# Will this change to a Trainium2 kernel pass its check?

The kernel runs 4 model parts in a row (falcon, t5enc, olmo, t5dec) on the 8 cores of one Trainium2 chip. It is written with Tile and Bass and kept as a source tree under src/, which a build step joins into one file. The check builds it, runs it in the instruction-level simulator with the race detector on, and compares the outputs with a reference. The source before the change passes.

## The change

~~~diff
--- a/src/falcon/down.py
+++ b/src/falcon/down.py
@@ -5,62 +5,48 @@
 from src.common.planner import Later, act_us, dve_us, mm_us
 from src.common.routes import ALL_ENGINES, NEAR_ENGINES, lanes_to_rank0, to_distance
 from src.falcon.config import DC, KF, NS
-def _down_order(s):
-    if s < NS - 1:
-        return [(i, 0, DC) for i in (1, 2, 3, 0)]
-    others = lambda lo, n: [(i, lo, n) for i in (1, 2, 3)]
-    own = [(0, lo, P) for lo in range(0, DC, P)]
-    return [*others(0, 256), own[0], *others(256, 128), *others(384, 128), *own[1:]]
 def plan_down(k, s):
-    rest = k.tile(f"rest{s}", [P, DC], F32, key="rest", plus=s * 2 * KB)
+    rest = k.rest[s] = k.tile(f"rest{s}", [P, DC], F32, key="rest", plus=s * 2 * KB)
     sum_base = lambda: k.nc.vector.tensor_tensor(rest[:], k.x2[s][:], k.b_down[:], ALU.add)
-    base = k.op(f"down{s}.base", {"dve": (0.6, k.scoped(f"down{s}", sum_base))}, [k.hid_ready[s][0]], 50 + s)
-    got, done = {c: base for c in range(0, DC, P)}, []
-    for n, (i, lo, width) in enumerate(_down_order(s)):
-        bank, cut, columns = ("acc", "s0", "acc", "s1")[n % 4], slice(lo, lo + width), range(lo, lo + width, P)
-        if s == NS - 1 and not i:
-            bank = "pv" if lo < 2 * P else "acc"
-        so_far = {got[c] for c in columns}
-        if i:
-            got.update(dict.fromkeys(columns, _plan_other(k, s, i, cut, bank, rest, so_far)))
-        else:
-            done.append((lo, width, _plan_own(k, s, cut, bank, rest, so_far)))
-    return done
-def _matmuls(k, s, i, cut, acc, f0, count):
-    pairs = ((k.hid[s][:, f, :], k.w_down[i][f // 4][:, f % 4, cut]) for f in range(f0, f0 + count))
-    return accumulate(k.nc, acc.opened()[:, : cut.stop - cut.start], pairs, start=f0 == 0, stop=f0 + count == KF)
-def _plan_own(k, s, cut, bank, rest, so_far):
-    name, width = f"down{s}.0.{cut.start}", cut.stop - cut.start
+    got = k.op(f"down{s}.base", {"dve": (0.6, k.scoped(f"down{s}", sum_base))}, [k.hid_ready[s][0]], 50 + s)
+    for i, bank in ((1, "acc"), (2, "s0"), (3, "acc")):
+        k.summed, k.sent = _plan_other(k, s, i, bank)
+        if s < NS - 1:
+            add = k.scoped(f"down{s}", lambda i=i: _add(k, s, i, rest[:]))
+            got = k.op(f"down{s}.{i}.add", {"dve": (dve_us(DC), add)}, [k.sent, got], 50 + s)
+    return _plan_own(k, s, got)
+def _add(k, s, i, out):
+    return k.nc.vector.tensor_tensor(out, k.rest[s][:], k.recv[s][:, i - 1, :], ALU.add)
+def _matmuls(k, s, i, acc, f0, count):
+    pairs = ((k.hid[s][:, f, :], k.w_down[i][f // 4][:, f % 4, :]) for f in range(f0, f0 + count))
+    return accumulate(k.nc, acc.opened()[:], pairs, start=f0 == 0, stop=f0 + count == KF)
+def _plan_own(k, s, got):
+    tag, bank = f"down{s}", "s1"
     acc = Later(lambda: k.tagged(bank, (P, DC), name="down"))
     steps = []
     for f0 in range(0, KF, 4):
         needs = [k.hid_ready[s][f0 // 4], k.ready_down[0][f0 // 4]]
-        steps.append((f0, mm_us(width, 4), lambda f0=f0: _matmuls(k, s, 0, cut, acc, f0, 4), needs))
-    first, prev = k.chain(name, f"down{s}", bank, steps, 50 + s)
-    final = lambda: k.nc.vector.tensor_tensor(k.final[s][:, cut], acc[:, :width], rest[:, cut], ALU.add)
-    cost = 0.1 + dve_us(width)
-    return k.op(f"{name}.final", {"dve": (cost, k.scoped(f"down{s}", final))}, [prev, *so_far], 5, closes=[first])
-def _plan_other(k, s, i, cut, bank, rest, so_far):
-    tag, lo, width = f"down{s}", cut.start, cut.stop - cut.start
+        steps.append((f0, mm_us(DC, 4), lambda f0=f0: _matmuls(k, s, 0, acc, f0, 4), needs))
+    first, prev = k.chain(f"{tag}.0", tag, bank, steps, 50 + s)
+    out = (k.final[s] if s < NS - 1 else k.rest[s])[:]
+    final = lambda: k.nc.vector.tensor_tensor(out, acc[:], k.rest[s][:], ALU.add)
+    return k.op(f"{tag}.final", {"dve": (0.1 + dve_us(DC), k.scoped(tag, final))}, [prev, got], 5, closes=[first])
+def _plan_other(k, s, i, bank):
+    tag = f"down{s}"
     acc = Later(lambda: k.tagged(bank, (P, DC), name="down"))
-    part = k.tile(f"part{s}_{i}_{lo}", [P, width], key="part", plus=((3 * s + i - 1) * DC + lo) * 2)
+    part = k.tile(f"part{s}_{i}", [P, DC], key="part", plus=(3 * s + i - 1) * DC * 2)
     def section():
         acc.open()
         done = {("act", 1): [part, acc[:]], ("pe", 1): [k.hid[s], *k.w_down[i]]}
         with k.relay.section(f"{tag}_{i}", done) as relay:
-            relay.step("pe", _matmuls(k, s, i, cut, acc, 0, KF))
+            relay.step("pe", _matmuls(k, s, i, acc, 0, KF))
             relay.wait(k.nc.scalar, "pe", 1)
-            relay.step("act", k.nc.scalar.copy(part[:], acc[:, :width]))
+            relay.step("act", k.nc.scalar.copy(part[:], acc[:]))
     deps = [*k.hid_ready[s], *k.ready_down[i]]
-    pe = k.op(f"{tag}.{i}.{lo}", {"pe": (mm_us(width, KF), k.scoped(tag, section))}, deps, 50 + s, opens=bank)
-    copied = k.op(f"{tag}.{i}.{lo}.copy", {"act": (act_us(width), lambda: None)}, [pe], 9, closes=[pe])
-    k.summed, k.sent = pe, _to_distance(k, s, i, cut, part, copied)
-    add = lambda: k.nc.vector.tensor_tensor(rest[:, cut], rest[:, cut], k.recv[s][:, i - 1, cut], ALU.add)
-    return k.op(f"{tag}.{i}.{lo}.add", {"dve": (dve_us(width), k.scoped(tag, add))}, [k.sent, *so_far], 50 + s)
-def _to_distance(k, s, i, cut, part, copied):
-    name, engines = f"part{s}_{i}_{cut.start}", ALL_ENGINES if i == 1 else NEAR_ENGINES
-    dst = k.recv[s][:, i - 1, cut]
-    return k.exchange(name, to_distance(name, engines, i, part[:], dst), "down", [dst], [copied], 8, 3.0)
+    pe = k.op(f"{tag}.{i}", {"pe": (mm_us(DC, KF), k.scoped(tag, section))}, deps, 50 + s, opens=bank)
+    copied = k.op(f"{tag}.{i}.copy", {"act": (act_us(DC), lambda: None)}, [pe], 9, closes=[pe])
+    name, engines, dst = f"part{s}_{i}", ALL_ENGINES if i == 1 else NEAR_ENGINES, k.recv[s][:, i - 1, :]
+    return pe, k.exchange(name, to_distance(name, engines, i, part[:], dst), "down", [dst], [copied], 8, 3.0)
 def plan_rows_to_all(k, s, ready, summed, sent):
     nc, tag = k.nc, f"rows{s}"
     turned = Later(lambda: k.tagged("st", (P, DC // P, P), BF16, name="rows_t"))
@@ -84,28 +70,29 @@
     q = k.op(f"{tag}.squares", {"act": (act_us(DC), k.scoped(tag, squares))}, [ready], 8)
     o = k.op(f"{tag}.out", {"dve": (0.7, k.scoped(tag, out))}, [t, q], 5, closes=[t])
     a = k.send(tag, send, [o, sent], 5, 12.0)
-    places = {0: k.final[s][:].unsqueeze(1), **{r: t[:] for r, t in k.natural[s].items()}}
-    _to_rank0(k, s, slice(0, DC), [ready, a], places)
-def _to_rank0(k, s, cut, deps, places):
-    name, width = f"natural{s}.{cut.start}", cut.stop - cut.start
-    runs = sorted(places)
-    def place(rank):
-        first = max(r for r in runs if r <= rank)
-        return places[first][:, rank - first, cut]
-    def send():
-        sets, piece = {name: range(1, 8)}, (k.final[s][:, cut], place)
-        to_rank0(k.ex, sets, [piece], own=False, lanes=lanes_to_rank0(small=width <= P), group="rows")
+    b = k.send(f"gather{s}", lambda: _send_rows(k, s), [ready, a], 5, 4.0)
+    k.op(f"store{s}", {"sp": (0.5, k.scoped(f"store{s}", lambda: _store_rows(k, s)))}, [b], 60)
+def _place(k, s, rank):
+    first = max(r for r in k.natural[s] if r <= rank)
+    return k.natural[s][first][:, rank - first, :]
+def _send_rows(k, s):
+    pieces = [(k.final[s][:], lambda rank: _place(k, s, rank))]
+    to_rank0(k.ex, {f"natural{s}": range(1, 8)}, pieces, own=False, lanes=lanes_to_rank0(small=False), group="rows")
+def _store_rows(k, s):
     pairs = []
-    for first in runs:
-        end = first + places[first].shape[1]
+    for first, places in {**k.natural[s], 0: k.final[s][:].unsqueeze(1)}.items():
+        end = first + places.shape[1]
         for lo, hi in ((first, min(end, 4)), (max(first, 4), end)):
             if lo < hi:
                 rows = slice((2 * s + lo // 4) * P, (2 * s + lo // 4 + 1) * P)
                 dst = k.prog.outs[0][rows, :].rearrange("p (c n) -> p c n", n=DC)
-                pairs.append((dst[:, lo % 4 : lo % 4 + hi - lo, cut], places[first][:, lo - first : hi - first, cut]))
-    arrived = k.send(f"gather{s}.{cut.start}", send, deps, 5, 4.0)
-    emit = k.scoped(f"store{s}", lambda: store_rows(k.tc, pairs))
-    k.op(f"store{s}.{cut.start}", {"sp": (0.5, emit)}, [arrived], 60)
-def plan_last_rows(k, s, lo, width, ready):
-    _to_rank0(k, s, slice(lo, lo + width), [ready], {0: k.rows[:]})
+                pairs.append((dst[:, lo % 4 : lo % 4 + hi - lo, :], places[:, lo - first : hi - first, :]))
+    store_rows(k.tc, pairs)
+def last_rows(k):
+    s = NS - 1
+    for i in (1, 2, 3):
+        _add(k, s, i, (k.final[s] if i == 3 else k.rest[s])[:])
+    _send_rows(k, s)
+    _store_rows(k, s)
+    k.ex.settle_all()
 
--- a/src/falcon/plan.py
+++ b/src/falcon/plan.py
@@ -11,10 +11,14 @@
     x=92, xn=100, h=108, w_qkv=124, v=148, ka=153, qa=161, pt=169, mix=181, junk=182,
     w_up2=92, w_up3=108,
     w_down1=124, w_down2=140, recv=156, part=168, rest=181,
-    nat0=81, nat1=116, nat2=76, nat2_6=123, nat2_7=180,
+    final0=76, final1=77, final2=78, final3=63,
+    nat0=84, nat1=116, nat2=79, nat2_6=123, nat2_7=180, nat3=56,
 )
 BANKS = dict(acc=(0, 1), s0=(2,), s1=(3,), st=(4,), pv=(6, 7))
 def plan():
     fixed = {name: at * KB for name, at in SBUF.items()}
-    return Plan({**fixed, "rows": X_AT["t5enc"]}, [(189 * KB, 204 * KB), (91 * KB, 92 * KB)])
+    fixed["rows"] = X_AT["t5enc"]
+    for s in range(3):
+        fixed |= {f"sum_cols{s}": 91 * KB + 64 * s, f"sum_rows{s}": 91 * KB + 256 + 64 * s, f"sums{s}": 91 * KB + 512 + 32 * s}
+    return Plan(fixed, [(189 * KB, 204 * KB)])
 
--- a/src/falcon/stages.py
+++ b/src/falcon/stages.py
@@ -3,7 +3,7 @@
 from src.common.planner import Planned
 from src.falcon.attention import plan_attention, plan_exchange_mix
 from src.falcon.config import DC, NB, NS
-from src.falcon.down import plan_down, plan_last_rows, plan_rows_to_all
+from src.falcon.down import plan_down, plan_rows_to_all
 from src.falcon.mlp import plan_load_w_down, plan_load_w_up, plan_up
 from src.falcon.oproj import plan_ln2, plan_loads_o, plan_o_proj
 from src.falcon.plan import BANKS, plan
@@ -48,32 +48,28 @@
     k.planner.run()
     k.ex.settle_all()
 def down_and_rows(k, guest, landing_sums):
-    k.rows = k.tile("rows3", [P, 8, DC], key="rows", plus=3 * 8 * KB)
-    k.final = [k.tile(f"final{s}", [P, DC], key="mix_src", plus=s * KB) for s in range(NS - 1)]
-    k.final.append(k.rows[:, 0, :])
+    k.final = [k.tile(f"final{s}", [P, DC]) for s in range(NS)]
     k.turned = [k.tile(f"turned{s}", [P, DC]) for s in range(NS - 1)]
     k.sums = [k.tile(f"sums{s}", [P, 1], F32) for s in range(NS - 1)]
     k.sum_cols, k.sum_rows = ([k.tile(f"sum_{name}{s}", [P, 32]) for s in range(NS - 1)] for name in ("cols", "rows"))
     for cols in k.sum_cols:
         k.nc.gpsimd.memset(cols[:], 0.0)
-    k.landing_sums = landing_sums()
+    k.landing_sums, k.rest = landing_sums(), {}
     k.xT = [k.tile(f"xT{s}", [P, 8, DC], key="rows", plus=s * 8 * KB) for s in range(NS - 1)]
-    counts = ((("nat0", 1, 7),), (("nat1", 1, 7),), (("nat2", 1, 5), ("nat2_6", 6, 1), ("nat2_7", 7, 1)))
-    k.natural = [{first: k.tile(name, [P, n, DC]) for name, first, n in slot} for slot in counts]
+    places = {"nat0": (0, 1, 7), "nat1": (1, 1, 7), "nat2": (2, 1, 5), "nat2_6": (2, 6, 1), "nat2_7": (2, 7, 1), "nat3": (3, 1, 7)}
+    k.natural = [{} for _ in range(NS)]
+    for name, (s, first, n) in places.items():
+        k.natural[s][first] = k.tile(name, [P, n, DC])
     k.recv = [k.tile(f"recv{s}", [P, 3, DC], key="recv", plus=s * 3 * KB) for s in range(NS)]
-    k.ex.open(33, [*k.recv, k.rows, *k.xT, *k.landing_sums, *(t for slot in k.natural for t in slot.values())])
-    behind_slot = guest(k, k.up_read[NS - 1][3])
-    done = {}
+    k.ex.open(24, [*k.recv, *k.xT, *k.landing_sums, *(t for slot in k.natural for t in slot.values())])
+    behind_slot, ready = guest(k, k.up_read[NS - 1][3]), {}
     for s in range(NS):
-        for lo, width, done[s] in plan_down(k, s):
-            if s < NS - 1:
-                behind_slot(s, done[s])
-            else:
-                plan_last_rows(k, s, lo, width, done[s])
+        ready[s] = plan_down(k, s)
+        if s < NS - 1:
+            behind_slot(s, ready[s])
         if s:
-            plan_rows_to_all(k, s - 1, done[s - 1], k.summed, k.sent)
+            plan_rows_to_all(k, s - 1, ready[s - 1], k.summed, k.sent)
     k.planner.run()
-    k.ex.settle_all()
     tiles = (k.xT[i // 2][:, block(i % 2, 4), :] for i in range(6))
     k.prog.next_x = NextX([t.rearrange("p c (b t) -> p (c b) t", t=P) for t in tiles], sums=k.landing_sums)
 
--- a/src/schedule.py
+++ b/src/schedule.py
@@ -1,5 +1,6 @@
 from functools import partial
 from src.common.program import program
+from src.falcon import down as falcon_down
 from src.falcon import stages as falcon
 from src.olmo import stages as olmo
 from src.t5dec import stages as t5dec
@@ -8,7 +9,7 @@
 STAGES = (
     ("falcon", falcon.up_to_hidden),
     ("falcon", falcon.down_and_rows, ("t5enc", t5enc.plan_early), ("t5enc", t5enc.landing_sums)),
-    ("t5enc", t5enc.start),
+    ("t5enc", t5enc.start, ("falcon", falcon_down.last_rows)),
     ("t5enc", t5enc.attention),
     ("t5enc", t5enc.hidden, ("olmo", olmo.load_half), ("t5dec", t5dec.load_source)),
     ("olmo", olmo.early),
--- a/src/t5enc/plan.py
+++ b/src/t5enc/plan.py
@@ -42,7 +42,8 @@
             fixed[name], at = at, at + size
     fixed |= {"g_a": 204 * KB, "g_rows": 205 * KB - 256 - 128, "own": X_AT["olmo own"]}
     fixed |= {f"ssq_in{n}": SSQ + 512 * n for n in range(3)}
-    rest = [(204 * KB + 32, 204 * KB + 896 - 256), (184 * KB, 189 * KB), (90 * KB, 92 * KB)]
+    fixed |= {"sumc0": 124 * KB, "sumc1": 124 * KB + 512, "g_m": 139 * KB}
+    rest = [(204 * KB + 32, 204 * KB + 896 - 256), (184 * KB, 187 * KB), (90 * KB, 92 * KB)]
     return Plan(fixed, [(189 * KB, SSQ), (SSQ + 2 * KB, 204 * KB), *rest], BANKS)
 def plan_first_loads(e, host, after):
     nc, rows = e.nc, e.tile("g_rows", [KD, P])
@@ -69,7 +70,7 @@
     return gain
 def weight(e, which, k, cols):
     return e.w_k[k // 8][:, k % 8, cols] if which == "w_k" else {"w_q": e.w_q, "w_v": e.w_v}[which][:, k, cols]
-def rest_loads(e):
+def load_bias(e):
     ins = e.ins
     strip = lambda h: bass.AP(ins["pos_bias"], h * NB, [[1, P], [1, STRIP]])
     loads = e.filled_parts("strip", HEADS, [P, STRIP], strip, "strips")
@@ -77,6 +78,8 @@
     e.g_m = e.tile("g_m", [P, 2])
     with e.nc.allow_non_contiguous_dma(reason="256 gains, 2 per partition"):
         e.stream.load([*loads, Load(e.g_m, ins["g_m"][:].rearrange("(m p) -> p m", p=P))])
+def rest_loads(e):
+    ins = e.ins
     rows = ins["w_o"][:, :].rearrange("(r p j) n -> p r j n", p=P, j=2)
     loads = [e.filled("w_o", [P, KD, CW], rows, lambda t: t[:].rearrange("p (r j) n -> p r j n", j=2))]
     halves = lambda key, k, n, name: e.filled_parts(
--- a/src/t5enc/stages.py
+++ b/src/t5enc/stages.py
@@ -9,7 +9,7 @@
 from src.t5enc.ffn import down, ffn_unit, ffn_up, send_hid, send_out, store_out
 from src.t5enc.oproj import ffn_columns, ffn_row, ffn_row_on_pool, ffn_stats, project_o, send_xy
 from src.t5enc.plan import (
-    RINGS, attention_tiles, early_tiles, ffn_tiles, plan, plan_first_loads, rest_loads, start_tiles,
+    RINGS, attention_tiles, early_tiles, ffn_tiles, load_bias, plan, plan_first_loads, rest_loads, start_tiles,
 )
 from src.t5enc.qkv import project_qk, project_v, row_broadcast, row_stats
 class Encoder(Layer):
@@ -39,12 +39,14 @@
     e.const.make("ones")
     nc.gpsimd.memset(e.ssq[3][:], 0.0)
     zero_one(nc, e.flip[:], [([[1, P]], 1 - P, 1)])
-def start(e):
+def start(e, last_rows):
     e.nc.scalar.preload_act_table_set("natural_log_exp_and_others")
     e.ring = e.banks(RINGS["start"])
     start_tiles(e)
+    load_bias(e)
+    run(START, start_steps(e))
+    last_rows()
     rest_loads(e)
-    run(START, start_steps(e))
     for i in range(NT):
         own_blocks(e.nc.gpsimd, e.xres[:, :, block(i)], e.xT[i], e.prog.pid(e.nc.gpsimd))
 def attention(e):
~~~

## Review

The diff moves load_bias and the START steps ahead of last_rows, pins sumc0, sumc1 and g_m at 124 KB and 139 KB in src/t5enc/plan.py, and shortens one free range to 187 KB. This look starts from that hunk: which encoder tiles are placed where, and which of them could meet the falcon tiles that last_rows still reads?

~~~text
$ cat -n src/t5enc/plan.py | sed -n '1,80p'
1	from concourse import bass
2	from src.common.arena import X_AT, Plan
3	from src.common.config import ALU, BF16, CW, D, F32, KB, KD, P, block
4	from src.common.planner import Later, dve_us
5	from src.common.stream import Load, by_blocks
6	from src.t5enc.config import (
7	    DH, FC, HEADS, NB, NF, NT, N_HID, N_NEXT, N_PB, N_PT, N_SEND, N_SN, N_XY, SSQ_GROUPS, STRIP, T,
8	)
9	SBUF = dict(
10	    w_g=0,
11	    strips=20,
12	    w_u=56,
13	    w_o=76, qt=84, kt=87,
14	    w_k=92, w_q=100, w_v=108,
15	    w_d=164,
16	)
17	MIX = 92 * KB
18	HID = (116 * KB, 126 * KB, 92 * KB, 102 * KB)
19	XYRAW = 136 * KB
20	SSQ = 189 * KB + 1344
21	SN = X_AT["olmo"]
22	PB = SN + N_SN * T * 4
23	PT = PB + N_PB * T * 2
24	BANKS = dict(pt=(0, 1), o=2, s=(4, 6))
25	RINGS = dict(start=(5, 2, 4, 3, 0, 1, 6, 7), attention=(3,), hand_over=(4, 5, 6, 7, 3), ffn=range(8))
26	def plan():
27	    fixed = {name: at * KB for name, at in SBUF.items()}
28	    for i in range(6):
29	        fixed |= {f"xy{i}": X_AT["t5enc"] + 4 * KB * i, f"mix{i}": MIX + 4 * KB * i, f"rows{i}": SN + 4 * KB * i}
30	        fixed[f"hid_all{i}"] = HID[i % N_HID]
31	    fixed |= {f"sn{n}": SN + T * 4 * n for n in range(N_SN)}
32	    fixed |= {f"pb{n}": PB + T * 2 * n for n in range(N_PB)}
33	    fixed |= {f"pt{n}": PT + T * 2 * n for n in range(N_PT)}
34	    fixed["xyraw"] = XYRAW
35	    at = 20 * KB
36	    for names, size in (
37	        (("gu0", "gu1", "gu2"), 4 * P), (("gl0", "gl1", "gl2"), 2 * P), (("rb2_0", "rb2_1"), 4 * P),
38	        (("hid0", "hid1", "hid2"), 10 * P), (("sst0", "sst1"), 512),
39	        ([f"outp{n}" for n in range(NT)], 2 * CW),
40	    ):
41	        for name in names:
42	            fixed[name], at = at, at + size
43	    fixed |= {"g_a": 204 * KB, "g_rows": 205 * KB - 256 - 128, "own": X_AT["olmo own"]}
44	    fixed |= {f"ssq_in{n}": SSQ + 512 * n for n in range(3)}
45	    rest = [(204 * KB + 32, 204 * KB + 896 - 256), (184 * KB, 189 * KB), (90 * KB, 92 * KB)]
46	    return Plan(fixed, [(189 * KB, SSQ), (SSQ + 2 * KB, 204 * KB), *rest], BANKS)
47	def plan_first_loads(e, host, after):
48	    nc, rows = e.nc, e.tile("g_rows", [KD, P])
49	    halves = e.filled_parts("w_k", 2, [P, 8, CW], lambda n: by_blocks(e.ins["w_k"][block(n, D // 2), :]), "w_k")
50	    w_q, w_v = (e.filled(name, [P, KD, CW], by_blocks(e.ins[name])) for name in ("w_q", "w_v"))
51	    e.w_k, e.w_q, e.w_v, e.g_a = [one.tile for one in halves], w_q.tile, w_v.tile, e.tile("g_a", [P, KD])
52	    emit = lambda: e.stream.soft(rows[:], e.ins["g_a"][:].rearrange("(k p) -> k p", p=P))
53	    loaded = host.op("t5enc.g_rows", {"pool": (1.0, emit)}, [after], 54, lag=16.0)
54	    turned = Later(lambda: host.tagged("st", (P, KD), BF16, name="gains_t"))
55	    turn = lambda: nc.tensor.transpose(turned.open()[:], rows[:], e.const.ident[0:KD, 0:KD])
56	    t = host.op("t5enc.turn_gains", {"pe": (0.1, turn)}, [loaded], 49, opens="st")
57	    copy = lambda: nc.vector.tensor_copy(e.g_a[:], turned[:])
58	    gains = host.op("t5enc.gains", {"dve": (0.1, copy)}, [t], 5, closes=[t])
59	    def gained(w, k, lo, n):
60	        by = e.g_a[:, k : k + n].unsqueeze(2).broadcast_to([P, n, CW])
61	        return lambda: nc.vector.tensor_tensor(w[:, lo : lo + n, :], w[:, lo : lo + n, :], by, ALU.mult)
62	    weights = ((("w_k", 0.5, halves[0], 0), ("w_k", 0.5, halves[1], 8)), (("w_q", 1.0, w_q, 0), ("w_v", 1.0, w_v, 0)))
63	    ready = {(n, k): host.load(f"t5enc.{n}{k}", size, [one], [after], prio=55) for n, size, one, k in sum(weights, ())}
64	    def gain(slot, behind):
65	        for n, _, one, k in weights[slot - 1] if slot else ():
66	            for lo in range(0, one.tile.shape[1], 2):
67	                ways = {"dve": (dve_us(2 * CW), gained(one.tile, k + lo, lo, 2))}
68	                host.op(f"t5enc.{n}{k + lo}.gained", ways, [ready[n, k], gains, behind], 95)
69	    return gain
70	def weight(e, which, k, cols):
71	    return e.w_k[k // 8][:, k % 8, cols] if which == "w_k" else {"w_q": e.w_q, "w_v": e.w_v}[which][:, k, cols]
72	def rest_loads(e):
73	    ins = e.ins
74	    strip = lambda h: bass.AP(ins["pos_bias"], h * NB, [[1, P], [1, STRIP]])
75	    loads = e.filled_parts("strip", HEADS, [P, STRIP], strip, "strips")
76	    e.bias = [one.tile for one in loads]
77	    e.g_m = e.tile("g_m", [P, 2])
78	    with e.nc.allow_non_contiguous_dma(reason="256 gains, 2 per partition"):
79	        e.stream.load([*loads, Load(e.g_m, ins["g_m"][:].rearrange("(m p) -> p m", p=P))])
80	    rows = ins["w_o"][:, :].rearrange("(r p j) n -> p r j n", p=P, j=2)
~~~

Those lines place strips at 20 KB, w_u at 56, w_o at 76, qt at 84, kt at 87, w_k at 92, w_d at 164; the tile lists of start_tiles and early_tiles were not shown, so the meeting question stays open. This look follows rest_loads past line 80: which start tiles exist, of what size, and which other loads follow?

~~~text
$ cat -n src/t5enc/plan.py | sed -n '80,150p'
80	    rows = ins["w_o"][:, :].rearrange("(r p j) n -> p r j n", p=P, j=2)
81	    loads = [e.filled("w_o", [P, KD, CW], rows, lambda t: t[:].rearrange("p (r j) n -> p r j n", j=2))]
82	    halves = lambda key, k, n, name: e.filled_parts(
83	        key, 2, [P, k, n], lambda half: by_blocks(ins[name][block(half, k * P), :]), key
84	    )
85	    w_g, w_u, w_d = halves("w_g", 8, FC, "w_gate"), halves("w_u", 8, FC, "w_up"), halves("w_d", 4 * NF, CW, "w_down")
86	    e.stream.load([*loads, w_g[0], w_u[0], w_g[1], w_u[1], *w_d])
87	    e.w_o = loads[0].tile
88	    e.w_g, e.w_u, e.w_d = ([one.tile for one in w] for w in (w_g, w_u, w_d))
89	def early_tiles(e):
90	    t = lambda name, shape, dtype=BF16: e.tile(name, [P, *shape], dtype)
91	    e.v, e.ssqcol, e.colf = t("v", [NT, HEADS, DH + 1]), e.tiles("ssqcol", 2, [P, 32]), t("colf", [32], F32)
92	    e.ssq.append(t("ssq_in3", [8 * 32 * len(SSQ_GROUPS[3])]))
93	    e.flip = t("flip", [P])
94	def start_tiles(e):
95	    t = lambda name, shape, dtype=BF16: e.tile(name, [P, *shape], dtype)
96	    e.xT, e.sums = e.prog.next_x.rows, e.prog.next_x.sums
97	    e.qt, e.kt = (e.tile(name, [P, 2, T]) for name in ("qt", "kt"))
98	    e.rb, e.xres = t("rb", [T], F32), t("xres", [2, T])
99	    e.mixq, e.mixt = e.tiles("mixq", 2, [P, CW]), e.tiles("mixt", 2, [P, 2 * P])
100	    e.xyp, e.sq = e.tiles("xyp", N_XY, [P, 2 * P]), e.tiles("sq", N_XY, [P, 2 * P])
101	    e.ssqrow = [t(f"ssqrow{n}", [32 * len(group)]) for n, group in enumerate(SSQ_GROUPS)]
102	    e.rowf, e.sumc = t("rowf", [32], F32), e.tiles("sumc", 2, [P, 8 * 32])
103	    e.ssx, e.rstd, e.split = t("ssx", [NT], F32), t("rstd", [NT], F32), t("split", [2 * NT])
104	    e.ssq2, e.rstd2, e.split2 = t("ssq2", [8 * NT], F32), t("rstd2", [NT], F32), t("split2", [2 * NT])
105	    e.nmax, e.rinv = t("nmax", [2 * 2 * NT], F32), t("rinv", [NT, HEADS], F32)
106	def attention_tiles(e):
107	    e.xy, e.mix = [], e.tiles("mix", 2, [P, 8, 2 * P])
108	    e.own = e.tile("own", [P, N_NEXT, CW])
109	    e.sn = e.tiles("sn", N_SN, [P, T], F32)
110	    e.pb, e.pt = e.tiles("pb", N_PB, [P, T]), e.tiles("pt", N_PT, [P, T])
111	def ffn_tiles(e):
112	    e.gu, e.gl, e.rb2 = e.tiles("gu", 3, [P, 2 * P]), e.tiles("gl", 3, [P, P]), e.tiles("rb2_", 2, [P, P], F32)
113	    e.hid, e.outp, e.sst = e.tiles("hid", N_SEND, [P, NF * P]), e.tiles("outp", NT, [P, CW]), e.tiles("sst", 2, [P, 256])
~~~

Load_bias would place strips at 20 KB and g_m; start_tiles allocates qt, kt, sumc0, sumc1 and others before last_rows; w_o, w_g, w_u and w_d follow it. The hazards are shared bytes, the exchange count 33 to 24, the moved settle_all and the DVE order. From the diff's k.ex.open and settle_all: who defines, opens and settles?

~~~text
$ grep -rnE 'settle|\.open\([0-9]|def (open|exchange|send|wait_in|expect)\b|^class |last_rows|^X_AT|^    t5enc=|^(HEADS|STRIP|NT|T|DC|NS|KF|CW|KD|D|DH|NB|KB)\b' src
src/schedule.py:26:    ("t5dec", t5dec.self_attention, *(("olmo", work) for work in (olmo.last_sums, olmo.last_scales, olmo.last_rows))),
src/common/handover.py:5:class NextX:
src/common/config.py:4:KB = 1024
src/common/config.py:8:D = 2048
src/common/config.py:9:KD = D // P
src/common/config.py:10:CW = D // N_CORES
src/common/arena.py:6:X_AT = {"t5enc": 32 * KB, "olmo": 140 * KB, "olmo own": 31 * KB, "t5dec": 128 * KB}
src/common/arena.py:12:class Plan:
src/common/arena.py:32:class Banks:
src/common/arena.py:39:class Arena:
src/common/stream.py:3:class Load:
src/common/stream.py:17:class Stream:
src/common/order.py:12:class Relay:
src/common/constants.py:13:class Constants:
src/common/exchange.py:12:class Group:
src/common/exchange.py:15:class Exchange:
src/common/exchange.py:18:    def open(self, slots, landing, alternate=False):
src/common/exchange.py:29:            self.settle_all()
src/common/exchange.py:37:            if self.over and name[0] != "settled":
src/common/exchange.py:47:            self.groups[name] = Group(self.slot(("settled", name)))
src/common/exchange.py:66:    def send(self, plan, group=None, then=None, engines=(ENG.Pool,), forget=False):
src/common/exchange.py:109:    def exchange(self, name, dst, src, pattern, group=None):
src/common/exchange.py:112:    def settle(self, name):
src/common/exchange.py:121:            self._settled(group, due[0], every)
src/common/exchange.py:124:                self._settled(group, due[rank_of(arm)], sources[rank_of(arm)])
src/common/exchange.py:125:    def _settled(self, group, count, sources):
src/common/exchange.py:128:    def settle_all(self, but=()):
src/common/exchange.py:131:                self.settle(name)
src/common/program.py:9:class Program:
src/common/program.py:31:class Layer:
src/common/planner.py:13:class Op:
src/common/planner.py:21:class Planner:
src/common/planner.py:87:class Later:
src/common/planner.py:90:    def open(self):
src/common/planner.py:97:class Planned(Layer):
src/common/planner.py:122:    def send(self, name, emit, deps, prio, lag):
src/common/planner.py:124:    def exchange(self, name, plan, group, zones, deps, prio, lag):
src/common/planner.py:129:    def settle(self, name, group, sent, us, prio):
src/common/planner.py:131:        return self.op(name, {"pool": (0.1, self.scoped(name, lambda: self.ex.settle(group)))}, [a], prio)
src/t5dec/stages.py:21:class CrossDecoder(Layer):
(79 lines in all)
~~~

The definitions are in src/common/exchange.py: open at 18, send at 66, settle at 112, settle_all at 128; X_AT puts t5enc at 32 KB. The grep output was capped after one line of src/t5dec/stages.py, so the uses in the stage files of falcon and t5enc stay open. This look follows the diff's k.ex.open and settle_all: how do slots and groups work?

~~~text
$ cat -n src/common/exchange.py | sed -n '1,80p'
1	from contextlib import ExitStack
2	import concourse.bass as bass
3	from concourse import mybir
4	from src.common.config import CHIP, ENG, N_CORES
5	from src.common.routes import ARMS, address, mask_of, rank_of
6	BY_SENDER = dict(repeat="R p f -> S p R f")
7	ROWS = dict(repeat="R p f -> S (R p) f")
8	SPREAD = dict(repeat="R (i j) f -> S (R i) (j f)", sizes={"i": 16, "j": 8})
9	TOKENS = dict(rearrange="R (S t) c -> S (t R) c")
10	TOKENS_STACKED = dict(rearrange="R (S t) c -> S (R t) c")
11	OWN_SENDS = "own sends"
12	class Group:
13	    def __init__(self, slot):
14	        self.slot, self.due, self.sources = slot, dict.fromkeys(range(N_CORES), 0), {r: [] for r in range(N_CORES)}
15	class Exchange:
16	    def __init__(self, tc):
17	        self.tc, self.cc = tc, None
18	    def open(self, slots, landing, alternate=False):
19	        self.close()
20	        self.landing, self.block = [t[:] for t in landing], ExitStack()
21	        self.cc = self.block.enter_context(
22	            self.tc.collective(
23	                replica_groups=CHIP, sems=slots, shared_outs=self.landing, alternate_barrier_sems=alternate
24	            )
25	        )
26	        self.slots, self.owed, self.groups, self.sent, self.over, self.taken = {}, {}, {}, {}, [], 0
27	    def close(self):
28	        if self.cc is not None:
29	            self.settle_all()
30	            assert self.taken == len(self.cc.sems) and not self.owed, (self.taken, list(self.owed))
31	            self.block.close()
32	            self.cc = None
33	    def land(self, *tiles):
34	        self.landing.extend(t[:] for t in tiles)
35	    def slot(self, name):
36	        if name not in self.slots:
37	            if self.over and name[0] != "settled":
38	                self.slots[name] = self.over.pop(0)
39	            else:
40	                assert self.taken < len(self.cc.sems), f"{name}: the block has {self.taken} semaphores"
41	                self.slots[name], self.taken = self.cc.sems[self.taken], self.taken + 1
42	        return self.slots[name]
43	    def reuse(self, *names):
44	        self.over += [self.slots[name] for name in names]
45	    def _group(self, name):
46	        if name not in self.groups:
47	            self.groups[name] = Group(self.slot(("settled", name)))
48	        return self.groups[name]
49	    def _owe(self, name, rank, count, aps):
50	        counts, zones = self.owed.setdefault(name, (dict.fromkeys(range(N_CORES), 0), []))
51	        counts[rank] += count
52	        zones.extend(ap for ap in aps if not any(ap is one for one in zones))
53	    def broadcast(self, name, dst, src, pattern, group=None):
54	        one = group and self._group(group)
55	        count = self.cc.remote_dma_broadcast_einops(
56	            dst, src, remote_sem=self.slot(name), local_sem=one.slot if one else None, **pattern
57	        )
58	        trigger = self.cc.last_trigger.ins
59	        self.sent.setdefault(name, []).append(trigger)
60	        self.tc.add_to_no_dep_group(OWN_SENDS, trigger)
61	        for rank in range(N_CORES):
62	            self._owe(name, rank, count, [dst])
63	            if one:
64	                one.due[rank] += self.tc.nc.gpsimd.remote_dma_broadcast_local_sem_inc
65	                one.sources[rank].append(src)
66	    def send(self, plan, group=None, then=None, engines=(ENG.Pool,), forget=False):
67	        one, seen = group and self._group(group), set()
68	        steps = {rank: plan(rank) for rank in range(N_CORES)}
69	        for rank, sends in steps.items():
70	            for name, moves in sends:
71	                self.slot(name)
72	                for lanes, _, dsts in moves:
73	                    for to, dst in dsts:
74	                        self._owe(name, to, len(lanes), [dst])
75	        for arm in self.tc.SwitchCoreId(list(engines), n=ARMS):
76	            rank = rank_of(arm)
77	            for name, moves in steps[rank]:
78	                transfers, taken = [], 0
79	                for lanes, src, dsts in moves:
80	                    mask = mask_of(lanes)
~~~

Lines 27 to 32 show that close settles everything and then asserts that the slots taken equal those opened, so the changed 24 must be exact. The settle body lies past line 80. This look follows it: what does settle wait on, which engine waits, and which tiles does the wait mark as written?

~~~text
$ cat -n src/common/exchange.py | sed -n '80,140p'
80	                    mask = mask_of(lanes)
81	                    assert not mask & taken, (name, rank, lanes)
82	                    taken |= mask
83	                    to = []
84	                    for core, dst in dsts:
85	                        rid, pnc = address(arm, core, mask)
86	                        to.append(bass.Dst(dst, rid=rid, pnc=pnc, write_sem=self.slot(name).sem))
87	                    transfers.append(bass.RemoteDMATransfer(dma_engine_mask=mask, srcs=[src], dsts=to))
88	                    if one and rank not in seen:
89	                        one.sources[rank].append(src)
90	                sent = self.cc.remote_dma_fused(transfers, local_sem=one.slot if one else None)
91	                if forget:
92	                    self.tc.declare_no_dep(sent.ins, group=OWN_SENDS, reason="no bytes in common with them")
93	                if one and rank not in seen:
94	                    one.due[rank] += taken.bit_count()
95	            seen.add(rank)
96	            if then:
97	                then(rank)
98	    def arrive(self, name, aps=None, hold=False):
99	        counts, zones = self.owed.pop(name)
100	        assert len(set(counts.values())) == 1, (name, counts)
101	        return self.cc.wait_inc(
102	            self.slot(name), counts[0], acquire=zones if aps is None else aps, block_collective=hold
103	        )
104	    def arrive_at(self, rank, name, aps):
105	        return self.cc.wait_inc(self.slot(name), self.owed[name][0][rank], acquire=aps)
106	    def forget_owed(self, names):
107	        for name in names:
108	            self.owed.pop(name, None)
109	    def exchange(self, name, dst, src, pattern, group=None):
110	        self.broadcast(name, dst, src, pattern, group)
111	        return self.arrive(name)
112	    def settle(self, name):
113	        group = self.groups[name]
114	        due, group.due = group.due, dict.fromkeys(range(N_CORES), 0)
115	        sources, group.sources = group.sources, {r: [] for r in range(N_CORES)}
116	        if len(set(due.values())) == 1:
117	            every = []
118	            for ap in (ap for r in range(N_CORES) for ap in sources[r]):
119	                if not any(ap is one for one in every):
120	                    every.append(ap)
121	            self._settled(group, due[0], every)
122	        elif any(due.values()):
123	            for arm in self.tc.SwitchCoreId([ENG.Pool], n=ARMS):
124	                self._settled(group, due[rank_of(arm)], sources[rank_of(arm)])
125	    def _settled(self, group, count, sources):
126	        if count:
127	            self.cc.wait_inc(group.slot, count, acquire_for_writing=sources, block_collective=True)
128	    def settle_all(self, but=()):
129	        for name in self.groups:
130	            if name not in but:
131	                self.settle(name)
132	    def forget(self, name, inst):
133	        for trigger in self.sent[name]:
134	            every = mybir.DependencyQuery.ANY_SYNC
135	            self.tc.declare_no_dep(inst.ins, trigger, query=every, reason="the arrivals cover this core's own block")
136	        return inst
137	    def forget_all(self, inst):
138	        self.tc.declare_no_dep(inst.ins, group=OWN_SENDS, reason="the arrivals cover this core's own block")
139	        return inst
~~~

Settle (112-127) waits only for local send counts and blocks the collective; arrivals are waited in arrive (98-103). The diff's own hunks give 12 part names and 4 natural names; the remainder of 24 is unchecked. This look follows the start hunk in src/t5enc/stages.py: do START steps open the exchange, and what do they write before last_rows?

~~~text
$ cat -n src/t5enc/stages.py | sed -n '14,93p'
14	from src.t5enc.qkv import project_qk, project_v, row_broadcast, row_stats
15	class Encoder(Layer):
16	    def __init__(self, prog):
17	        super().__init__(prog, "t5enc", plan())
18	        self.rows, self.hid_all = {}, {}
19	    def next_bank(self):
20	        return self.ring.next([P, 512], name="ring")
21	def plan_early(e, host, after):
22	    early_tiles(e)
23	    gain = plan_first_loads(e, host, after)
24	    host.op("t5enc.constants", {"dve": (0.5, lambda: constants(e))}, [after], prio=95)
25	    host.op("t5enc.late_constants", {"pool": (4.0, lambda: late_constants(e))}, [after], prio=95)
26	    return gain
27	def landing_sums(e):
28	    e.ssq = [e.tile(f"ssq_in{n}", [P, 8 * 32 * len(SSQ_GROUPS[n])]) for n in range(3)]
29	    for ssq in e.ssq:
30	        e.nc.gpsimd.memset(ssq[:], 0.0)
31	    return [ssq[:, 0 : 8 * 32] for ssq in e.ssq]
32	def constants(e):
33	    nc = e.nc
34	    for col in (*e.ssqcol, e.colf):
35	        nc.vector.memset(col[:], 0.0)
36	    nc.vector.memset(e.v[:, :, :, DH : DH + 1], 1.0)
37	def late_constants(e):
38	    nc = e.nc
39	    e.const.make("ones")
40	    nc.gpsimd.memset(e.ssq[3][:], 0.0)
41	    zero_one(nc, e.flip[:], [([[1, P]], 1 - P, 1)])
42	def start(e):
43	    e.nc.scalar.preload_act_table_set("natural_log_exp_and_others")
44	    e.ring = e.banks(RINGS["start"])
45	    start_tiles(e)
46	    rest_loads(e)
47	    run(START, start_steps(e))
48	    for i in range(NT):
49	        own_blocks(e.nc.gpsimd, e.xres[:, :, block(i)], e.xT[i], e.prog.pid(e.nc.gpsimd))
50	def attention(e):
51	    attention_tiles(e)
52	    e.ex.open(24, [*e.mix, *e.ssq, e.own])
53	    attention_banks(e)
54	    e.ring = e.banks(RINGS["attention"])
55	    e.s = [e.bank("s", [P, 1024], n=n) for n in range(2)]
56	    run(ATTENTION, attention_steps(e))
57	def hidden(e, halves, sources):
58	    attention_banks(e)
59	    ffn_tiles(e)
60	    e.steps = {**attention_steps(e), **feed_forward_steps(e), "L": halves, "E": sources}
61	    e.ring = e.banks(RINGS["hand_over"])
62	    run(HAND_OVER, e.steps)
63	    e.ring = e.banks(RINGS["ffn"])
64	    run(HIDDEN, e.steps)
65	def rows(e, next_transposes):
66	    e.prog.next_x = NextX([e.rows[i][:].rearrange("p r c -> p (r c)") for i in range(N_NEXT)], e.own)
67	    e.prog.next_x.behind = e.hid_all[NT - 1][:]
68	    run(ROWS, {**e.steps, "I": next_transposes})
69	def last_stores(e):
70	    run(LAST_STORES, e.steps)
71	def attention_banks(e):
72	    e.pt_bank, e.o_bank = [e.bank("pt", [P, 512], n=n) for n in range(2)], e.bank("o", [P, 512])
73	def start_steps(e):
74	    evacs = []
75	    return {
76	        "U": lambda s: row_stats(e, s),
77	        "R": lambda i: row_broadcast(e, e.split[:, 2 * i : 2 * i + 2], e.rb[:, block(i)]),
78	        "K": lambda i: evacs.append(project_qk(e, "w_k", i)),
79	        "E": lambda i: evacs.pop(0)(),
80	        "Q": lambda i: project_qk(e, "w_q", i)(),
81	        "V": lambda b: project_v(e, b)(),
82	    }
83	START = "K0 K1 U0 R0 E0 U1 R1 E1 K2 R2 E2 K3 R3 E3 U2 K4 R4 E4 K5 R5 E5 Q0 V0"
84	ATTENTION = """
85	    S0 Q2 S1 Q1 P0 V5 S2 V1 P1 V4 S3 V3 P2 S4 V2 P3 S5 A0 Q3 A1 N0 P4 M0 A2 P5 S6 Q4 S7 A3 N1
86	    Q5 P6 M1 S8 A4 P7 A5 S9 N2 O0 P8 A6 X0 S10 H1 A7 M2 N3 P9 S11 O1
87	"""
88	HAND_OVER = """
89	    A8 M3 A9 N4 P10 P11 X1 M4 A10 A11 F0.0 N5 O2 O3 M5
90	"""
91	HIDDEN = """
92	    F0.1 X2 F0.2 F0.3 X3 O4 O5 E0 E1 E2 X4 F0.4 L0 X5 G1 L1 G2 L2 D0 G3 L3 D1 G4 W0 G5 W1
93	"""
~~~

START (73-83) opens no exchange; attention does at line 52, after last_rows, so the settle of open still precedes it. START now runs with the falcon's last slot live. From Plan in the plan hunks, this look follows src/common/arena.py: does it look at whether an encoder tile lands on bytes of a live falcon tile such as rest, recv, nat or final?

~~~text
$ cat -n src/common/arena.py | sed -n '1,80p'
1	from concourse import mybir
2	from src.common.config import BF16, F32, KB, P
3	SBUF_BYTES = 212_480
4	BANK, BANKS = 2048, 8
5	CONST_AT = 209_792
6	X_AT = {"t5enc": 32 * KB, "olmo": 140 * KB, "olmo own": 31 * KB, "t5dec": 128 * KB}
7	def size_of(shape, dtype):
8	    size = mybir.dt.size(dtype)
9	    for n in shape[1:]:
10	        size *= n
11	    return -(-size // 32) * 32
12	class Plan:
13	    def __init__(self, fixed, small, banks=()):
14	        self.fixed, self.free, self.placed = fixed, [list(stretch) for stretch in small], {}
15	        self.banks = dict(banks)
16	        self.asked = set()
17	    def check(self):
18	        entries = {*self.fixed, *(("bank", name) for name in self.banks)}
19	        assert self.asked >= entries, entries - self.asked
20	    def leave(self, n):
21	        self.free[n][0] = self.free[n][1]
22	    def place(self, key, size):
23	        self.asked.add(key)
24	        if key in self.fixed:
25	            return self.fixed[key]
26	        if key not in self.placed:
27	            stretch = next((s for s in self.free if s[0] + size <= s[1]), None)
28	            assert stretch, f"no {size} bytes left for {key}: {self.free}"
29	            self.placed[key] = stretch[0]
30	            stretch[0] += size
31	        return self.placed[key]
32	class Banks:
33	    def __init__(self, arena, order):
34	        self.arena, self.order, self.turn = arena, list(order), 0
35	    def next(self, shape, dtype=F32, name="turn"):
36	        index = self.order[self.turn % len(self.order)]
37	        self.turn += 1
38	        return self.arena.bank(f"{name}_b{index}", index, shape, dtype)
39	class Arena:
40	    def __init__(self, sbuf, psum):
41	        self.sbuf, self.psum = sbuf, psum
42	    def tile(self, plan, name, shape, dtype=BF16, key=None, plus=0, bufs=1):
43	        size = size_of(shape, dtype)
44	        at = plan.place(key or name, size * bufs) + plus
45	        assert shape[0] <= P and at + size * bufs <= SBUF_BYTES, (name, at, size)
46	        return self.sbuf.tile(list(shape), dtype, name=name, offset=at, bufs=bufs)
47	    def bank(self, name, index, shape, dtype=F32):
48	        assert index * BANK + size_of(shape, dtype) <= BANKS * BANK, (name, index)
49	        return self.psum.tile(list(shape), dtype, name=name, offset=BANK * index)
~~~

Line 46 of src/common/arena.py hands each tile its fixed offset with no look at who lies there. In src/t5enc/plan.py the pins 124 KB and 124.5 KB lie above HID's first entry, 116 KB, and the pin 139 KB lies above XYRAW, 136 KB; the sizes of the tiles placed there are not printed. Who creates and last uses xyraw, hid_all, g_m and sumc?

~~~text
$ grep -rnE 'xyraw|hid_all|g_m\b|sumc|e\.xyp|^SSQ_GROUPS|N_HID|N_XY|^ *(HEADS|STRIP|NT|T|DH|NB|NF|FC|HEADS, .*|N_.*) =|SSQ_GROUPS =|STRIP|e\.bias' src/t5enc
src/t5enc/stages.py:8:from src.t5enc.config import DH, NF, NT, N_HID, N_NEXT, N_SEND, SSQ_GROUPS, T
src/t5enc/stages.py:18:        self.rows, self.hid_all = {}, {}
src/t5enc/stages.py:67:    e.prog.next_x.behind = e.hid_all[NT - 1][:]
src/t5enc/stages.py:113:            e.xyraw = e.tile("xyraw", [P, 2, T])
src/t5enc/stages.py:155:        if i >= N_HID:
src/t5enc/stages.py:156:            e.ex.arrive(f"rows{i - N_HID}", hold=True)
src/t5enc/config.py:3:NT = T // P
src/t5enc/config.py:4:HEADS, DH = 4, 64
src/t5enc/config.py:5:FC = FF // N_CORES
src/t5enc/config.py:6:NF = FC // P
src/t5enc/config.py:8:NB = 2 * T - 1
src/t5enc/config.py:9:STRIP = T + (NT - 1) * P
src/t5enc/config.py:10:N_SN, N_PB, N_PT = 2, 4, 8
src/t5enc/config.py:11:N_XY = 3
src/t5enc/config.py:12:N_HID = 4
src/t5enc/config.py:13:N_SEND = 3
src/t5enc/config.py:14:SSQ_GROUPS = ((0,), (1,), (2, 3), (4, 5))
src/t5enc/config.py:15:N_NEXT = 2
src/t5enc/config.py:19:        "w_q": cols, "w_k": cols, "w_v": cols, "pos_bias": (ALL8, None), "w_o": cols, "g_m": (ALL8,),
src/t5enc/plan.py:7:    DH, FC, HEADS, NB, NF, NT, N_HID, N_NEXT, N_PB, N_PT, N_SEND, N_SN, N_XY, SSQ_GROUPS, STRIP, T,
src/t5enc/plan.py:30:        fixed[f"hid_all{i}"] = HID[i % N_HID]
src/t5enc/plan.py:34:    fixed["xyraw"] = XYRAW
src/t5enc/plan.py:74:    strip = lambda h: bass.AP(ins["pos_bias"], h * NB, [[1, P], [1, STRIP]])
src/t5enc/plan.py:75:    loads = e.filled_parts("strip", HEADS, [P, STRIP], strip, "strips")
src/t5enc/plan.py:76:    e.bias = [one.tile for one in loads]
src/t5enc/plan.py:77:    e.g_m = e.tile("g_m", [P, 2])
src/t5enc/plan.py:79:        e.stream.load([*loads, Load(e.g_m, ins["g_m"][:].rearrange("(m p) -> p m", p=P))])
src/t5enc/plan.py:100:    e.xyp, e.sq = e.tiles("xyp", N_XY, [P, 2 * P]), e.tiles("sq", N_XY, [P, 2 * P])
src/t5enc/plan.py:102:    e.rowf, e.sumc = t("rowf", [32], F32), e.tiles("sumc", 2, [P, 8 * 32])
src/t5enc/attention.py:20:            out=sn, in0=e.s[hh][:, 0:T], in1=e.bias[h][:, c0 : c0 + T], scale=-1.0, scalar=3.0e38,
src/t5enc/ffn.py:51:    land = e.hid_all[i] = e.tile(f"hid_all{i}", [P, 8, NF * P])
src/t5enc/ffn.py:58:    nc, bank, hid = e.nc, e.next_bank(), e.hid_all[i]
src/t5enc/ffn.py:59:    residual = ((bank[:, block(m)], e.xyraw[:, m, block(i)]) for m in range(lo // P, hi // P))
src/t5enc/qkv.py:7:    two, columns = slice(2 * s, 2 * s + 2), e.sumc[s % 2]
src/t5enc/oproj.py:5:from src.t5enc.config import NT, N_XY, SSQ_GROUPS
src/t5enc/oproj.py:11:    xy = e.xyraw[:, :, block(i)]
src/t5enc/oproj.py:13:    pay = e.xyp[i % N_XY]
src/t5enc/oproj.py:15:        nc.vector.tensor_scalar(pay[:, block(m)], xy[:, m, :], e.g_m[:, m : m + 1], None, ALU.mult)
src/t5enc/oproj.py:16:    sq = e.sq[i % N_XY]
src/t5enc/oproj.py:22:    e.ex.broadcast(f"xy{i}", e.xy[i][:], e.xyp[i % N_XY][:], BY_SENDER)
(41 lines in all)
~~~

xyraw is 2 by T at 136 KB and hid_all0 is created later at 116 KB; sumc is indexed in src/t5enc/qkv.py:7, row statistics. A sharper hazard follows from settle: turned, a source of the rows sends, is unpinned, so its bytes may be rb's. Which falcon tiles go through the free ranges, in which order and size?

~~~text
$ grep -rnE '\.(tile|tiles|filled|filled_parts)\(|t\("|[a-z_0-9]+=[0-9]+,|Plan\(|fixed|^[A-Z, ]+ = [^(]' src/falcon
src/falcon/stages.py:18:    k.h_mid = k.tile("h_mid", [P, 8, KD // 4 * P], key="h", plus=8 * KB)
src/falcon/stages.py:19:    k.h_in = k.tile("h_in", [P, 8, KD // 2 * P])
src/falcon/stages.py:20:    k.mix_in = [k.tile(f"mix_in{s}", [P, 8, 2, P], key="mix_in", plus=s * 4 * KB) for s in range(NS)]
src/falcon/stages.py:21:    k.h2 = [k.tile(f"h2_{s}", [P, 4, 4, P], key="h2", plus=s * 4 * KB) for s in range(NS)]
src/falcon/stages.py:22:    k.st2 = [k.tile(f"st2_{s}", [P, 4, 6], F32) for s in range(NS)]
src/falcon/stages.py:28:    k.junk = [(k.tile(f"junk{n}", [P, 512], key="junk", plus=n * KB), None) for n in range(2)]
src/falcon/stages.py:29:    mix_src = [k.tile(f"mix_src{s}", [P, 2, 2, P], key="mix_src", plus=s * KB) for s in range(NS)]
src/falcon/stages.py:51:    k.rows = k.tile("rows3", [P, 8, DC], key="rows", plus=3 * 8 * KB)
src/falcon/stages.py:52:    k.final = [k.tile(f"final{s}", [P, DC], key="mix_src", plus=s * KB) for s in range(NS - 1)]
src/falcon/stages.py:54:    k.turned = [k.tile(f"turned{s}", [P, DC]) for s in range(NS - 1)]
src/falcon/stages.py:55:    k.sums = [k.tile(f"sums{s}", [P, 1], F32) for s in range(NS - 1)]
src/falcon/stages.py:56:    k.sum_cols, k.sum_rows = ([k.tile(f"sum_{name}{s}", [P, 32]) for s in range(NS - 1)] for name in ("cols", "rows"))
src/falcon/stages.py:60:    k.xT = [k.tile(f"xT{s}", [P, 8, DC], key="rows", plus=s * 8 * KB) for s in range(NS - 1)]
src/falcon/stages.py:62:    k.natural = [{first: k.tile(name, [P, n, DC]) for name, first, n in slot} for slot in counts]
src/falcon/stages.py:63:    k.recv = [k.tile(f"recv{s}", [P, 3, DC], key="recv", plus=s * 3 * KB) for s in range(NS)]
src/falcon/down.py:15:    rest = k.tile(f"rest{s}", [P, DC], F32, key="rest", plus=s * 2 * KB)
src/falcon/down.py:46:    part = k.tile(f"part{s}_{i}_{lo}", [P, width], key="part", plus=((3 * s + i - 1) * DC + lo) * 2)
src/falcon/config.py:2:T, FF = 1024, 8192
src/falcon/config.py:3:DH = 64
src/falcon/config.py:4:NB = T // P
src/falcon/config.py:5:NS = 4
src/falcon/config.py:6:HC = 4
src/falcon/config.py:7:FC = HC * DH
src/falcon/config.py:8:DC = D // 4
src/falcon/config.py:9:FFC = FF // 4
src/falcon/config.py:10:KF = FFC // P
src/falcon/config.py:11:EPS = 1e-5
src/falcon/start.py:23:    raw = k.tile("ga_ba_raw", [P, 2, KD])
src/falcon/start.py:24:    ab = k.tile("ga_ba", [P, 2, KD], F32)
src/falcon/start.py:31:        own = k.tile("ga_ba_" + tag, [P, 2, n], F32)
src/falcon/start.py:47:    raw = k.tile("rows_" + names[0], [sum(count), P])
src/falcon/start.py:48:    out = k.tile("cols_" + names[0], [P, sum(count)], F32)
src/falcon/start.py:66:    k.ka = k.tile("ka", [P, 2, 2, T])
src/falcon/start.py:67:    k.qa = k.tile("qa", [P, 2, 2, T])
src/falcon/start.py:82:    k.mask_t = k.tile("mask_t", [P, P])
src/falcon/start.py:83:    k.mask_q = k.tile("mask_q", [P, 512])
src/falcon/start.py:84:    slope = k.tile("slope", [P, HC])
src/falcon/start.py:85:    k.m_cols = [k.tile(f"m_cols{n}", [P, 2, P]) for n in range(2)]
src/falcon/start.py:114:    col = k.tile("aux_c_sb", [P, 2], F32)
src/falcon/start.py:121:    kr = op("key_rows", {"pool": (2.4, key_rows)}, [*k.zeroed, after], prio=2, lag=3.0)
(83 lines in all)
~~~

The list was capped inside src/falcon/start.py; it shows st2, turned and several start tiles without key, but neither the whole order nor the pinned names, so turned's offset is open. This look narrows to tile calls without a key, plus the falcon pin table: what precedes turned in the stretch from 189 KB, and which names are pinned?

~~~text
$ grep -rnE '\.(tile|tiles|filled|filled_parts)\([^=]*$|^    ([a-z_0-9]+=[0-9]+, ?)+|key="mix_src"|def (filled|late)' src/falcon
src/falcon/stages.py:19:    k.h_in = k.tile("h_in", [P, 8, KD // 2 * P])
src/falcon/stages.py:22:    k.st2 = [k.tile(f"st2_{s}", [P, 4, 6], F32) for s in range(NS)]
src/falcon/stages.py:29:    mix_src = [k.tile(f"mix_src{s}", [P, 2, 2, P], key="mix_src", plus=s * KB) for s in range(NS)]
src/falcon/stages.py:52:    k.final = [k.tile(f"final{s}", [P, DC], key="mix_src", plus=s * KB) for s in range(NS - 1)]
src/falcon/stages.py:54:    k.turned = [k.tile(f"turned{s}", [P, DC]) for s in range(NS - 1)]
src/falcon/stages.py:55:    k.sums = [k.tile(f"sums{s}", [P, 1], F32) for s in range(NS - 1)]
src/falcon/stages.py:56:    k.sum_cols, k.sum_rows = ([k.tile(f"sum_{name}{s}", [P, 32]) for s in range(NS - 1)] for name in ("cols", "rows"))
src/falcon/stages.py:62:    k.natural = [{first: k.tile(name, [P, n, DC]) for name, first, n in slot} for slot in counts]
src/falcon/start.py:23:    raw = k.tile("ga_ba_raw", [P, 2, KD])
src/falcon/start.py:24:    ab = k.tile("ga_ba", [P, 2, KD], F32)
src/falcon/start.py:31:        own = k.tile("ga_ba_" + tag, [P, 2, n], F32)
src/falcon/start.py:47:    raw = k.tile("rows_" + names[0], [sum(count), P])
src/falcon/start.py:48:    out = k.tile("cols_" + names[0], [P, sum(count)], F32)
src/falcon/start.py:66:    k.ka = k.tile("ka", [P, 2, 2, T])
src/falcon/start.py:67:    k.qa = k.tile("qa", [P, 2, 2, T])
src/falcon/start.py:82:    k.mask_t = k.tile("mask_t", [P, P])
src/falcon/start.py:83:    k.mask_q = k.tile("mask_q", [P, 512])
src/falcon/start.py:84:    slope = k.tile("slope", [P, HC])
src/falcon/start.py:85:    k.m_cols = [k.tile(f"m_cols{n}", [P, 2, P]) for n in range(2)]
src/falcon/start.py:114:    col = k.tile("aux_c_sb", [P, 2], F32)
src/falcon/mlp.py:10:    loads = k.filled_parts(f"{name}_", 4, shape, lambda part: lambda: by_blocks(src(part)), key)
src/falcon/mlp.py:27:    hid = k.tile(f"hid{s}", [P, KF, P], **over)
src/falcon/plan.py:4:    w_up0=0, w_up1=16,
src/falcon/plan.py:5:    x_late=0,
src/falcon/plan.py:6:    h_in=16,
src/falcon/plan.py:7:    w_o=32, mix_in=48,
src/falcon/plan.py:8:    h2=64,
src/falcon/plan.py:9:    x2=80,
src/falcon/plan.py:10:    mix_src=88,
src/falcon/plan.py:11:    x=92, xn=100, h=108, w_qkv=124, v=148, ka=153, qa=161, pt=169, mix=181, junk=182,
src/falcon/plan.py:12:    w_up2=92, w_up3=108,
src/falcon/plan.py:13:    w_down1=124, w_down2=140, recv=156, part=168, rest=181,
src/falcon/plan.py:14:    nat0=81, nat1=116, nat2=76, nat2_6=123, nat2_7=180,
src/falcon/qkv.py:20:    k.v = k.tile("v", [P, NB, HC, DH + 1])
src/falcon/ln1.py:11:    nc, out, ve = k.nc, k.tile(name, [P, 1], F32), k.tile(name + "_ve", [P, 1], F32)
src/falcon/oproj.py:18:    loads = k.filled_parts("w_o", 8, [P, 2, DC], lambda i: lambda: w_o_rows(i), "w_o")
src/falcon/oproj.py:22:    b_down = k.filled("b_down", [P, DC], on_all(k.ins["b_down"][:]))
~~~

The pin table shows turned without a pin; key-less tiles ahead of it include st2, mask tiles, ga_ba, rows and cols tiles. rb lies in the second encoder stretch after v, flip and the early tiles. To learn turned's offset, this look follows the printed src/falcon/start.py tile lines: how many of each are made and how large?

~~~text
$ cat -n src/falcon/start.py | sed -n '18,96p'
18	    k.ready_ident = op("ident", {"pool": (0.7, lambda: const.make("ident", "minus_half"))}, prio=0)
19	    k.ready_pid_act = op("pid_act", {"act": (2.3, lambda: k.prog.pid(nc.scalar))}, prio=-1)
20	    op("warm_up", {"pe": (7.0, lambda: warm_up(74))}, [k.ready_zeros], prio=-1)
21	    pid = op("pid_dve", {"dve": (2.0, lambda: k.prog.pid(nc.vector))}, prio=-1)
22	    k.vec, k.ready_vec = {}, {}
23	    raw = k.tile("ga_ba_raw", [P, 2, KD])
24	    ab = k.tile("ga_ba", [P, 2, KD], F32)
25	    column = lambda name: k.ins[name][:].rearrange("(p n) -> p n", p=P)
26	    loads = [Load(raw, column(name), raw[:, i, :]) for i, name in enumerate(("g_a", "b_a"))]
27	    loaded = k.load("ga_ba", 0.1, loads, prio=0.12)
28	    c = op("ga_ba", {"dve": (0.1, lambda: nc.vector.tensor_copy(ab[:], raw[:]))}, [loaded], 0.1)
29	    _put_vectors(k, ab, ("g_a", "b_a"), KD, c)
30	    for tag, n in (("q", 4), ("h", 8)):
31	        own = k.tile("ga_ba_" + tag, [P, 2, n], F32)
32	        def pick(n=n, own=own):
33	            first = (k.prog.pid(nc.vector) % (KD // n)) * n
34	            nc.vector.tensor_copy(own[:], ab[:, :, bass.ds(first, n)])
35	        own_ready = op("pick_" + tag, {"dve": (0.15, pick)}, [c, pid], prio=0.9)
36	        _put_vectors(k, own, ("g_a" + tag, "b_a" + tag), n, own_ready)
37	def column(k, name, i):
38	    tile, at = k.vec[name]
39	    return tile[:, at + i : at + i + 1]
40	def _put_vectors(k, tile, names, width, ready):
41	    for i, name in enumerate(names):
42	        k.vec[name] = (tile[:].rearrange("p a b -> p (a b)"), i * width)
43	        k.ready_vec[name] = ready
44	def plan_vectors(k, names, load_prio, prio, load_after, turn_after):
45	    nc = k.nc
46	    count = [k.ins[n].shape[0] // P for n in names]
47	    raw = k.tile("rows_" + names[0], [sum(count), P])
48	    out = k.tile("cols_" + names[0], [P, sum(count)], F32)
49	    at, loads = 0, []
50	    for name, n in zip(names, count):
51	        def emit(name=name, n=n, at=at):
52	            k.stream.soft(raw[at : at + n, :], k.ins[name][:].rearrange("(n p) -> n p", p=P))
53	        loads.append(k.op(name, {"pool": (1.0, emit)}, [load_after], load_prio, lag=3.0))
54	        k.vec[name] = (out, at)
55	        at += n
56	    turned = Later(lambda: k.tagged("s1", (P, sum(count)), BF16, name="cols_t"))
57	    def turn():
58	        nc.tensor.transpose(turned.open()[:], raw[:], k.const.ident[: sum(count), : sum(count)])
59	    t = k.op("turn_" + names[0], {"pe": (0.2, turn)}, [*loads, k.ready_ident, turn_after], prio, opens="s1")
60	    copy = lambda: nc.vector.tensor_copy(out[:], turned[:])
61	    c = k.op("cols_" + names[0], {"dve": (0.2, copy)}, [t], prio, closes=[t])
62	    for name in names:
63	        k.ready_vec[name] = c
64	def plan_zero_scores(k):
65	    nc, op = k.nc, k.op
66	    k.ka = k.tile("ka", [P, 2, 2, T])
67	    k.qa = k.tile("qa", [P, 2, 2, T])
68	    def zero_ka(n):
69	        return lambda: nc.gpsimd.memset(k.ka[:, n // 4, n // 2 % 2, n % 2 * T // 2 : (n % 2 + 1) * T // 2], 0.0)
70	    def zero_qa(pair):
71	        dst = k.qa[:, pair, :, :].rearrange("p e (a b) -> p (e a) b", b=P)
72	        src = lambda: k.const.ident[:].unsqueeze(1).broadcast_to((P, 2 * T // P, P))
73	        return lambda: nc.scalar.activation(dst, src(), ACTF.Copy, scale=0.0)
74	    piece = lambda n, pace=None: op(
75	        f"zero_ka{n}", {"pool": (0.46, zero_ka(n))}, [k.ready_ident], prio=0.7, pace=pace
76	    )
77	    k.zeroed = [piece(n) for n in range(4)]
78	    k.zeroed += [op(f"zero_qa{n}", {"act": (1.9, zero_qa(n))}, [k.ready_ident], prio=0.1) for n in range(2)]
79	    k.zero_rest = lambda after: k.zeroed.extend(piece(n, after) for n in range(4, 8))
80	def plan_alibi(k, after):
81	    nc, op = k.nc, k.op
82	    k.mask_t = k.tile("mask_t", [P, P])
83	    k.mask_q = k.tile("mask_q", [P, 512])
84	    slope = k.tile("slope", [P, HC])
85	    k.m_cols = [k.tile(f"m_cols{n}", [P, 2, P]) for n in range(2)]
86	    rows = np.zeros((3, T), np.float32)
87	    rows[0] = 1.0
88	    rows[1] = np.arange(T) // P * P
89	    rows[2] = np.arange(T) % P
90	    const = nc.inline_tensor(rows, name="alibi_rows")
91	    def key_rows():
92	        for pair in range(2):
93	            k.stream.soft(k.ka[64:67, pair, 0, :], const[:, :])
94	            k.stream.soft(k.ka[0:3, pair, 1, :], const[:, :])
95	    def mask_t():
96	        nc.gpsimd.memset(k.mask_t[:], 0.0)
~~~

Start.py shows small tiles: 64, 128, 32 and 64 bytes of ga_ba, 256 plus 4 per column, rounded up to 32, for each plan_vectors call, mask_t 256, mask_q 1024, slope 32, m_cols twice 512. The number of plan_vectors calls and the rest before turned are still open. This look follows those names: which calls, sizes, overrides or skipped stretches remain in src/falcon?

~~~text
$ grep -rnE 'plan_vectors\(|leave\(|over = |over\[|, over|over=|dict\(key|\.tile\($|\.tile\([^)]*\], (BF16|F32), |_ve"|ln1_stats|row_stats|plan_stats\(|plan_ln1\(|k\.x2\b.*tile|tile\(.*x2|tile\(f"[a-z0-9_]*\{[a-z]\}", \[P, [^,]*\], .*=|b_down|tile\("aux|_small\(|_rstd\(|_invert\(' src/falcon
src/falcon/stages.py:28:    k.junk = [(k.tile(f"junk{n}", [P, 512], key="junk", plus=n * KB), None) for n in range(2)]
src/falcon/stages.py:52:    k.final = [k.tile(f"final{s}", [P, DC], key="mix_src", plus=s * KB) for s in range(NS - 1)]
src/falcon/down.py:15:    rest = k.tile(f"rest{s}", [P, DC], F32, key="rest", plus=s * 2 * KB)
src/falcon/down.py:16:    sum_base = lambda: k.nc.vector.tensor_tensor(rest[:], k.x2[s][:], k.b_down[:], ALU.add)
src/falcon/config.py:19:        "w_down": (DIE, None), "b_down": (DIE,),
src/falcon/start.py:44:def plan_vectors(k, names, load_prio, prio, load_after, turn_after):
src/falcon/start.py:114:    col = k.tile("aux_c_sb", [P, 2], F32)
src/falcon/mlp.py:26:    over = {} if s == 0 else dict(key="h2", plus=(s - 1) * 4 * KB)
src/falcon/attention.py:1:from src.common.attention import exponents, mix_values, over_sums
src/falcon/attention.py:10:    m8 = k.tile("m8", [P, HC], F32, bufs=2)
src/falcon/attention.py:11:    m8a = k.tile("m8a", [P, HC], F32, bufs=2)
src/falcon/attention.py:102:    rec = k.tile("rec", [P, HC], F32, bufs=2)
src/falcon/qkv.py:95:    plan_vectors(k, ("b_k", "b_q", "b_v"), 0.5, 0.9, k.ready_ident, at[KD - 1])
src/falcon/qkv.py:118:    plan_vectors(k, ("b_up", "g_m", "b_m"), 8.2, 8.2, k.k_done[2], k.q_done[4])
src/falcon/ln1.py:10:def plan_rstd(k, name, mv, after, prio):
src/falcon/ln1.py:11:    nc, out, ve = k.nc, k.tile(name, [P, 1], F32), k.tile(name + "_ve", [P, 1], F32)
src/falcon/ln1.py:12:    a = k.op(name + "_ve", {"dve": (0.1, lambda: shifted(nc.vector, ve[:], mv[:, 1:2], 1.0, EPS))}, [after], prio)
src/falcon/ln1.py:17:    st = k.tile("ln1_st", [P, 4, 6], F32, bufs=2)
src/falcon/ln1.py:18:    mv = k.tile("ln1_mv", [P, 2], F32, bufs=2)
src/falcon/ln1.py:26:    rs, ready = plan_rstd(k, f"rs{tag}", mv, ag, prio)
src/falcon/ln1.py:73:        x = self.x[b] = k.tile(f"x{b}", [P, D], key="x", plus=b * 4 * KB)
src/falcon/oproj.py:22:    b_down = k.filled("b_down", [P, DC], on_all(k.ins["b_down"][:]))
src/falcon/oproj.py:23:    bias, k.b_down = k.load("biases", 0.25, [b_o, b_down], [k.x_done[1]], prio=1.1), b_down.tile
src/falcon/oproj.py:29:        x2 = k.tile(f"x2_{s}", [P, DC], F32, key="x2", plus=s * 2 * KB)
src/falcon/oproj.py:56:    mv = k.tile("ln2_mv", [P, 2], F32, bufs=2)
src/falcon/oproj.py:59:    rs, ready = plan_rstd(k, f"{tag}_rs", mv, ag, 7)
~~~

The last lines leave hid0 unpinned (src/falcon/mlp.py:26-27), list two plan_vectors calls and b_down ahead of turned (st2 stood in the earlier lists), and show no skipped stretch; x2 is pinned over nat0 and nat2 as before. Turned's exact offset stays unproven, likely above rb. The semaphores taken by the xT and sums sends were not read either.

## Verdict

1. The change puts load_bias and START before the last slot's adds of the received parts, its row sends and stores, and settle_all (last_rows).
2. Live tiles: rest3 at 187-189 KB, recv3 at 165-168, nat3 at 56-63, final3 at 63. The start pins at 20, 84, 87, 124 and 139 KB and the range cut at 187 (src/t5enc/plan.py:9-15, 42-46, diff) miss them. w_u, w_o and w_d follow last_rows.
3. sumc and g_m lie in the old w_down1 range. hid_all0 comes later (ffn.py:51); xyraw starts at 136 KB and likely ends at 139, as qt's 3 KB pitch suggests. Closed only as far as that size holds.
4. Send sources formerly settled before START: final and the sums are pinned clear of the start tiles. turned is not. rb follows the early tiles in the second stretch; ahead of turned come hid0 (4 KB), b_down (1 KB), masks and vectors, so turned likely lies above rb, under xres and mix tiles written after last_rows. This weighs most and stays open; what an overlap would do was not read.
5. Semaphores: 12 part, 4 natural, 2 settled; the xT and sums sends likely take the other 6 of 24. exchange.py:30 asserts the total; open.
6. Attention opens its collective after last_rows (stages.py:52), so settling precedes closing; last_rows needs nothing from START.
7. x2 under nat0 and nat2 was present before; its ordering was not read; open. Passing is likeliest.

Forecast: passes.

## The check

~~~text
tile_stack_falcon_t5_olmo_t5dec.py: 50 modules, 3283 lines
Relative error of output 0 in the simulator: 4.741e-03
Relative error of output 1 in the simulator: 6.374e-03
Relative error of output 2 in the simulator: 7.238e-03
Relative error of output 3 in the simulator: 8.209e-03
1 passed
~~~

## What the pass rests on

The check passed, so no hazard fired; turned's place stays unproven but harmless here. Safety likely rests on sumc staying off rest3 (187 to 189 KB): START uses sumc before last_rows adds into rest3. From src/t5enc/qkv.py:7: which engines write and read sumc in row_stats?

~~~text
$ cat -n src/t5enc/qkv.py | sed -n '1,50p'
1	from src.common.config import ALU, AX, CW, D, KD, P, block
2	from src.common.norms import in_two, inv_root, inv_root_act, times_rows
3	from src.common.pe import accumulate, column_to_all, project_T
4	from src.t5enc.config import DH, HEADS, RMS_EPS
5	from src.t5enc.plan import weight
6	def row_stats(e, s):
7	    two, columns = slice(2 * s, 2 * s + 2), e.sumc[s % 2]
8	    e.nc.vector.transpose(*(t.rearrange("p (r c) -> p r c", c=32) for t in (columns[:], e.sums[s])))
9	    by_tile = columns[:].rearrange("p (g r c) -> p g r c", g=2, c=32)[:, :, :, 0:2]
10	    e.nc.vector.tensor_reduce(out=e.ssx[:, two], in_=by_tile, axis=AX.XY, op=ALU.add)
11	    split = e.split[:, 4 * s : 4 * s + 4].rearrange("p (i n) -> p i n", n=2)
12	    inv_root_act(e.nc, e.rstd[:, two], e.ssx[:, two], 1.0 / D, RMS_EPS)
13	    in_two(e.nc.vector, split, e.rstd[:, two])
14	def rows_of(e, col, out_rows):
15	    e.nc.vector.transpose(e.rowf[:], col[:])
16	    for q in range(4):
17	        e.nc.gpsimd.partition_broadcast(
18	            out_rows[:, 32 * q : 32 * q + 32], e.rowf[32 * q : 32 * q + 1, :], channels=P
19	        )
20	def rstd_of(e, ssq, rstd, split=None):
21	    inv_root(e.nc, rstd, ssq, 1.0 / D, RMS_EPS, e.const.minus_half[:, 0:1])
22	    if split is not None:
23	        in_two(e.nc.gpsimd, split, rstd)
24	def row_broadcast(e, split, out_row):
25	    bank = e.next_bank()
26	    column_to_all(e.nc, bank[:, 0:P], [split[:, n : n + 1] for n in range(2)], e.const.ident[:])
27	    e.nc.vector.tensor_copy(out_row, bank[:, 0:P])
28	def project_qk(e, which, i):
29	    bank, x = e.next_bank(), lambda k: e.xT[i][:, k, :]
30	    project_T(e.nc, lambda m: bank[:, block(m)], lambda k, m: weight(e, which, k, block(m)), x)
31	    return lambda: scale_qk(e, which, i, bank)
32	def scale_qk(e, which, i, bank):
33	    nc = e.nc
34	    out = (e.qt if which == "w_q" else e.kt)[:, :, block(i)]
35	    ps = bank[:, 0 : 2 * P].rearrange("p (m t) -> p m t", m=2)
36	    if which == "w_q":
37	        rb = e.rb[:, block(i)].unsqueeze(1).broadcast_to([P, 2, P])
38	        nc.vector.scalar_tensor_tensor(out, ps[:, :, ::-1], 0.125, rb[:, :, ::-1], ALU.mult, ALU.mult)
39	    else:
40	        times_rows(nc, out, ps, e.rb[:, block(i)])
41	def project_v(e, b):
42	    bank = e.next_bank()
43	    accumulate(e.nc, bank[:, 0:CW], ((e.xT[b][:, k, :], weight(e, "w_v", k, slice(0, CW))) for k in range(KD)))
44	    values = bank[:, 0:CW].rearrange("p (h d) -> p h d", h=HEADS)
45	    return lambda: e.nc.vector.tensor_scalar(e.v[:, b, :, 0:DH], values, e.rstd[:, b : b + 1], None, ALU.mult)
~~~

This look follows the Arena.tile call with offset= in src/common/arena.py:46 into the library: where do lib/concourse files define how a tile placed over another waits for the release of the older one?

~~~text
$ grep -rnE 'tile slot|overlap.*(tile|offset|slot)|released? (when|after|at|once)|last use|offset: int|def release|waiting for tile' lib/concourse
(library or docs, not printed)
~~~

Row_stats writes sumc on nc.vector (qkv.py:8) and reduces it there (10); the grep pointed to offset and release in lib/concourse/tile_rust.pyi at 128 and 174. Last_rows also adds on nc.vector. This look follows those lines: does a tile at an offset wait for the last use of an older tile, even one later in the program?

~~~text
$ cat -n lib/concourse/tile_rust.pyi | sed -n '105,184p'
(library or docs, not printed)
~~~

Those lines show signatures, with offset among the arguments of tile, but not when an older tile is released, so the answer is open. This look follows the offset argument into docs: what do the pages say of tiles that share an address, their release, and a use of the older tile after the younger one?

~~~text
$ grep -rnE 'offset=|overlapping tile|last (use|read|access)|released|deadlocked|potentially conflicting' docs
(library or docs, not printed)
~~~

The grep pointed to docs/trainium-docs/programming-models/02-tile.md:48: tiles placed with offset= may share bytes, and Tile puts in waits all the same. This look reads that section on from line 48: until which users does it wait, and what becomes of an older tile read after the younger one was written?

~~~text
$ cat -n docs/trainium-docs/programming-models/02-tile.md | sed -n '44,75p'
(library or docs, not printed)
~~~

The section on tile offsets in 02-tile.md showed that the first write of a tile placed with offset= waits for the last use of those tiles that were written before it on the same bytes, and it names cases of shared bytes in which the compile stops with a deadlock. It did not show whether the scheduler may move the later use forward. This patch places sumc0 on rest3's first bytes: does the build then stop?

Pinning sumc0 at 124 KB keeps the START statistics off rest3, at 187 to 189 KB (rest at 181 KB plus 3 times 2 KB). With sumc0 at 187 KB, the nc.vector transpose of row_stats, the first write of sumc0, must wait for rest3's last use. That use is an nc.vector add of last_rows, placed after START in the program. If the scheduler keeps each engine's order, the transpose and the adds wait for each other, and the build should refuse the kernel as a deadlock.

~~~diff
--- a/src/t5enc/plan.py
+++ b/src/t5enc/plan.py
@@ -42,7 +42,7 @@
             fixed[name], at = at, at + size
     fixed |= {"g_a": 204 * KB, "g_rows": 205 * KB - 256 - 128, "own": X_AT["olmo own"]}
     fixed |= {f"ssq_in{n}": SSQ + 512 * n for n in range(3)}
-    fixed |= {"sumc0": 124 * KB, "sumc1": 124 * KB + 512, "g_m": 139 * KB}
+    fixed |= {"sumc0": 187 * KB, "sumc1": 124 * KB + 512, "g_m": 139 * KB}
     rest = [(204 * KB + 32, 204 * KB + 896 - 256), (184 * KB, 187 * KB), (90 * KB, 92 * KB)]
     return Plan(fixed, [(189 * KB, SSQ), (SSQ + 2 * KB, 204 * KB), *rest], BANKS)
 def plan_first_loads(e, host, after):
~~~

The build should stop with a Tile scheduler deadlock: the transpose into sumc0 on the vector engine should wait for the slot of rest3, whose last add stands behind it on the same engine; likely no simulator run.

~~~text
tile_stack_falcon_t5_olmo_t5dec.py: 50 modules, 3283 lines
E   concourse.bass_interp.DeadlockException: Deadlock detected!
E   Tile sumc0_11633 (needed by I-11726, InstStreamTranspose from src/t5enc/qkv.py:8) is waiting for a slot of tag 'offset=191488 bytes=512 bufs=1 align_bytes=32' of pool 'arena' (bufs=1); live tiles on the bytes of that tag's free slots: rest3_6850.
E   If tiles on the same bytes must be live at the same time, give one of them other bytes, for example with offset= or a larger ring window.
Core 0 deadlocked waiting for tile slot sumc0_11633 (space=SB, bytes=65536, tag=Some("offset=191488 bytes=512 bufs=1 align_bytes=32_arena_95")) in I-11726
(cores stuck: [0]; every core's waits and its program are in check.log)
1 failed
~~~

## Why

The changed kernel places sumc0 (src/t5enc/plan.py) at 124 KB, away from rest3 at 187 KB, and passes. START's row_stats writes sumc0 on nc.vector (src/t5enc/qkv.py:8) before last_rows in src/falcon/down.py uses rest3 for its additions, also on nc.vector. With sumc0 alone moved to 187 KB, Tile's scheduler stopped the build: the transpose into sumc0 waited for a slot while rest3 was live on those bytes. The runs do not isolate the other pins, the range cut at 187 KB, turned's unpinned place, the 24 semaphores or the later settle_all.

In these runs, writing sumc0 ahead of rest3's last use held on separate bytes and failed on shared ones; before the change, rest3's uses belonged to down_and_rows, the stage ahead of START, so this order did not arise.

Read before the verdict: src/t5enc/plan.py:1-80, src/t5enc/plan.py:80-150, src/common/exchange.py:1-80, src/common/exchange.py:80-140, src/t5enc/stages.py:14-93, src/common/arena.py:1-80, src/falcon/start.py:18-96.
